# Will this change to a Trainium2 kernel pass its check?

The kernel runs 3 model parts in a row (sana, mpt1b, qwenmoe) on the 8 cores of one Trainium2 chip. It is written with Tile and Bass and kept as a source tree under src/, which a build step joins into one file. The check builds it, runs it in the instruction-level simulator with the race detector on, and compares the outputs with a reference. The source before the change passes.

## The change

~~~diff
--- a/src/common/ln_cols.py
+++ b/src/common/ln_cols.py
@@ -74,8 +74,8 @@
     nc.vector.tensor_scalar(square, mv[:, i, 1:2], EPS[0], None, ALU.add).then_inc(v, 1)
     nc.gpsimd.wait_ge(v, 2 * (s.tiles + i) + 2)
     inverse_root_on_pool(k, b[s.tag + "r"][:, i : i + 1], square).then_inc(k.sem("mid_p"), 1)
-def scale_weight(k, s, chunks, gain):
+def scale_weight(k, engine, chunks, gain):
     for j, w in enumerate(chunks):
         g = k.buf["cols"][:, gain + j : gain + j + 1]
-        k.nc.gpsimd.tensor_scalar(w, w, g, None, ALU.mult).then_inc(k.sem("mid_g"), 1)
+        engine.tensor_scalar(w, w, g, None, ALU.mult).then_inc(k.sem("mid_g"), 1)
 
--- a/src/mpt1b/ln_mid.py
+++ b/src/mpt1b/ln_mid.py
@@ -18,8 +18,7 @@
     b = k.buf
     ln_cols.turn(k, NORM, i, b["m.zs"], b["m.h2O"][:, i, :])
     gather_rows(k, b["m.h2T"][:, i].rearrange("p (r g) f -> p r (g f)", g=2), b["m.h2O"][:, i, :], arrival(k, "mh2", i))
-def scale_weight(k):
-    for j in range(4):
-        k.nc.gpsimd.wait_ge(filled(k, f"m.up{j}"), 16)
-        ln_cols.scale_weight(k, NORM, [k.buf[f"m.up{j}"][:, c, :] for c in range(4)], G_M + 4 * j)
+def scale_weight(k, j):
+    k.nc.vector.wait_ge(filled(k, f"m.up{j}"), 16)
+    ln_cols.scale_weight(k, k.nc.vector, [k.buf[f"m.up{j}"][:, c, :] for c in range(4)], G_M + 4 * j)
 
--- a/src/sana/up.py
+++ b/src/sana/up.py
@@ -7,7 +7,6 @@
 from src.common.stream import filled
 from src.sana.config import B_M, B_UP, BIAS, BLOCKS, BROW_PARTS, CHUNKS, COLS, F_UP, G_M, UP
 from src.sana.dense import product
-from src.sana.ln_mid import NORM
 from src.sana.plan import COL_PARTS, COL_RESTS
 def clear(k):
     k.nc.vector.memset(k.buf["hidR"][:], 0.0)
@@ -25,7 +24,7 @@
     nc.scalar.wait_ge(k.full[SIDE], BIAS + 1)
     nc.scalar.copy(b["bvec"][:], k.bank[SIDE][:, 0:COLS]).then_inc(k.free[SIDE], 1)
     nc.gpsimd.wait_ge(k.full[SIDE], BIAS + 1)
-    ln_cols.scale_weight(k, NORM, [w[:, c, :] for c in range(CHUNKS)], G_M)
+    ln_cols.scale_weight(k, nc.gpsimd, [w[:, c, :] for c in range(CHUNKS)], G_M)
 def step(k, t):
     nc, b, n = k.nc, k.buf, UP + t
     if t == 0:
--- a/src/schedule.py
+++ b/src/schedule.py
@@ -103,8 +103,7 @@
         else:
             alibi.load(k, t - 2)
         project.values(k, t)
-        if t == 0:
-            consts.turn_vectors(k, 1)
+    consts.turn_vectors(k, 1)
     up.prepare(k)
     k.nc.gpsimd.wait_ge(k.sem("door"), 16)
     project.query(k, 0)
@@ -171,7 +170,6 @@
     for i in range(1, 4):
         down.step(k, i)
 def mpt_attention(k):
-    m_ln_mid.scale_weight(k)
     m_ln_in.measure(k, 0)
     m_ln_in.normalize(k, 0)
     pe.warm(k, 24, 4)
@@ -184,13 +182,16 @@
         qkv.keys(k, i)
         if i:
             attend.score(k, i - 1)
+            m_ln_mid.scale_weight(k, i - 1)
         if i < 2:
             m_ln_in.turn(k, i + 1)
         qkv.values(k, i)
         qkv.turn(k, i)
         if i:
             attend.mix(k, i - 1)
+    m_ln_mid.scale_weight(k, 2)
     attend.score(k, 2)
+    m_ln_mid.scale_weight(k, 3)
     m_out.step(k, 0)
     q_rows.send_residual(k)
     attend.mix(k, 2)
~~~

## Review

The change moves the MPT scale of the m.up weights from the GpSimd engine to the vector engine and later in mpt_attention, and moves consts.turn_vectors(k, 1) after a loop. Which lines of src/ name mid_g, scale_weight, m.up or turn_vectors?

~~~text
$ grep -rnE 'mid_g|scale_weight|m\.up|turn_vectors' src
src/mpt1b/ln_mid.py:21:def scale_weight(k):
src/mpt1b/ln_mid.py:23:        k.nc.gpsimd.wait_ge(filled(k, f"m.up{j}"), 16)
src/mpt1b/ln_mid.py:24:        ln_cols.scale_weight(k, NORM, [k.buf[f"m.up{j}"][:, c, :] for c in range(4)], G_M + 4 * j)
src/mpt1b/plan.py:69:    up = [(f"m.up{j}", narrow(2 + j), (4, MID), _chunks(w[512 * j : 512 * (j + 1), :]), free[j]) for j in range(4)]
src/mpt1b/up.py:11:        nc.tensor.wait_ge(k.sem("mid_g"), NORM.gains + CHUNKS)
src/mpt1b/up.py:13:    pairs = [(b["m.h2T"][:, i, c, :], b[f"m.up{c // 4}"][:, c % 4, 512 * g : 512 * (g + 1)]) for c in range(CHUNKS)]
src/sana/up.py:28:    ln_cols.scale_weight(k, NORM, [w[:, c, :] for c in range(CHUNKS)], G_M)
src/sana/up.py:32:        nc.tensor.wait_ge(k.sem("mid_g"), CHUNKS)
src/schedule.py:88:    consts.turn_vectors(k, 0)
src/schedule.py:107:            consts.turn_vectors(k, 1)
src/schedule.py:174:    m_ln_mid.scale_weight(k)
src/common/consts.py:63:def turn_vectors(k, part):
src/common/ln_cols.py:77:def scale_weight(k, s, chunks, gain):
src/common/ln_cols.py:80:        k.nc.gpsimd.tensor_scalar(w, w, g, None, ALU.mult).then_inc(k.sem("mid_g"), 1)
~~~

The change touches three places in src/schedule.py. In what order does the schedule issue the steps around the first of them?

~~~text
$ cat -n src/schedule.py | sed -n '60,139p'
60	    consts.fill(k)
61	    plan.clear_chunks(k)
62	    ln_in.load(k, 0, k.nc.scalar)
63	    consts.load_tables(k)
64	    consts.load_vectors(k, 0)
65	    k.core = k.nc.sync.partition_id()
66	    k.head0 = plan.first_column(k.nc.sync, k.core)
67	    k.nc.sync.wait_ge(k.sem("chunks"), 2)
68	    stream.issue(k, loads[0:1])
69	    ln_in.load(k, 1, k.nc.sync)
70	    stream.issue(k, loads[1:2])
71	    k.nc.gpsimd.wait_ge(k.sem("chunks"), 2)
72	    k.nc.gpsimd.wait_ge(stream.filled(k, "sana.wv"), 16 * plan.HEAD_PARTS)
73	    plan.load_rests(k)
74	    for t in (2, 3):
75	        ln_in.load(k, t, k.nc.sync)
76	    stream.issue(k, loads[2:3])
77	    out.load(k)
78	    out.add_bias(k)
79	    stream.issue(k, loads[3:])
80	def sana_attention(k):
81	    acts.use(k, acts.LOG_EXP)
82	    state.clear(k)
83	    ln_mid.clear(k)
84	    up.clear(k)
85	    ln_in.measure(k, 0)
86	    consts.cast_tables(k)
87	    ln_in.normalize(k, 0)
88	    consts.turn_vectors(k, 0)
89	    ln_in.turn(k, 0)
90	    ln_in.measure(k, 1)
91	    consts.load_vectors(k, 1)
92	    dense.load_rows(k)
93	    pe.warm(k, 20, 1)
94	    for t in range(4):
95	        project.keys(k, t)
96	        if t < 3:
97	            ln_in.normalize(k, t + 1)
98	            ln_in.turn(k, t + 1)
99	        if t == 2:
100	            ln_mid.share_means(k)
101	        if t < 2:
102	            ln_in.measure(k, t + 2)
103	        else:
104	            alibi.load(k, t - 2)
105	        project.values(k, t)
106	        if t == 0:
107	            consts.turn_vectors(k, 1)
108	    up.prepare(k)
109	    k.nc.gpsimd.wait_ge(k.sem("door"), 16)
110	    project.query(k, 0)
111	    state.gather(k)
112	    project.query(k, 1)
113	    project.turn_query(k, 0)
114	    mix.attend(k, 0)
115	    project.query(k, 2)
116	    mix.turn(k, 0)
117	    project.turn_query(k, 1)
118	    mix.attend(k, 1)
119	    project.query(k, 3)
120	    mix.turn(k, 1)
121	    project.turn_query(k, 2)
122	    mix.attend(k, 2)
123	    project.turn_query(k, 3)
124	    mix.turn(k, 2)
125	    mix.attend(k, 3)
126	    mix.turn(k, 3)
127	    ln_mid.put_means(k)
128	    alibi.make(k)
129	def sana_mlp(k):
130	    acts.use(k, acts.GELU)
131	    keys.turn(k, 0)
132	    pe.warm(k, 10, 4)
133	    out.step(k, 0)
134	    m_ln_mid.share_means(k)
135	    out.step(k, 1)
136	    ln_mid.turn(k, 0)
137	    out.share(k, 0)
138	    out.step(k, 2)
139	    ln_mid.turn(k, 1)
~~~

The schedule moves turn_vectors part 1 from after project.values at t = 0 to after the whole loop, just before up.prepare, and spreads the m.up scale between the attend steps. Hazards to test: columns read before part 1 writes them, PSUM bank counts or PE order, a blocked queue, and mid_g counts. What does consts.turn_vectors write and wait for?

~~~text
$ cat -n src/common/consts.py | sed -n '1,80p'
1	import numpy as np
2	from src.common.arena import SIDE
3	from src.common.kit import BF, F32, P
4	from src.common.pe import flip
5	VECTORS = (
6	    (("sana_g_a", 0, 2240), ("sana_b_a", 18, 2240)),
7	    (("sana_g_m", 36, 0), ("sana_b_m", 54, 0), ("mpt1b_g_a", 72, 2048), ("mpt1b_g_m", 88, 2048), ("qwenmoe_g_a", 104, 2048)),
8	)
9	FIRST, ROWS, PARTS = (0, 36), (36, 84), (4, 11)
10	BUFFERS = {
11	    "ident": ("keep", 0, (P, P), BF),
12	    "ones": ("keep", 256, (P, P), BF),
13	    "cols": ("keep", 512, (P, 120), F32),
14	    "eps": ("keep", 992, (P, 4), F32),
15	    "vecs0": ("work", 30208, (ROWS[0], P), BF),
16	    "vecs1": ("work", 29952, (ROWS[1], P), BF),
17	    "smask": ("keep", 1120, (P, 132), BF),
18	    "delta": ("keep", 17504, (P, 16, 16), BF),
19	    "pick": ("keep", 18016, (P, 16), BF),
20	    "tables": ("work", 27808, (P, 532), F32),
21	}
22	EPS = (1e-5, 1e-6, -0.5)
23	def tables(k):
24	    heads, one = np.arange(P) // 32, np.eye(16)
25	    same = np.concatenate([heads[:, None] == heads[None, :], heads[:, None] == np.arange(4)[None, :]], axis=1)
26	    columns = [np.eye(P), same, np.tile(one.reshape(1, -1), (P, 1)), np.tile(one, (8, 1))]
27	    k.table["tables"] = k.nc.inline_tensor(np.concatenate(columns, axis=1).astype(np.float32), name="tables")
28	def fill(k):
29	    nc, b = k.nc, k.buf
30	    for part in range(2):
31	        last = nc.vector.memset(b[f"vecs{part}"][:], 0.0)
32	    last.then_inc(k.sem("const"), 1)
33	    nc.vector.memset(b["ones"][:], 1.0)
34	    for i, e in enumerate(EPS):
35	        last = nc.vector.memset(b["eps"][:, i : i + 1], e)
36	    last.then_inc(k.sem("const"), 1)
37	def load_vectors(k, part):
38	    nc, rows = k.nc, k.buf[f"vecs{part}"]
39	    nc.scalar.wait_ge(k.sem("const"), 1)
40	    for name, column, length in VECTORS[part]:
41	        row, whole, source = column - FIRST[part], length // P, k.ins[name]
42	        parts = [(rows[row : row + whole, :], source[0 : whole * P].rearrange("(k p) -> k p", p=P))]
43	        if not length:
44	            per = source.rearrange("(r f) -> r f", r=8)
45	            parts = [(rows[row + g : row + 16 : 2, :], per[:, P * g : P * (g + 1)]) for g in range(2)]
46	            for h, w in ((0, 16), (1, 8)):
47	                out = rows[row + 16 + h : row + 17 + h, :].rearrange("o (r p) -> o r p", r=8)[:, :, 0:w]
48	                parts.append((out, per[:, 256 + 16 * h : 256 + 16 * h + w].unsqueeze(0)))
49	        if length % P:
50	            parts.append((rows[row + whole : row + whole + 1, 0 : length % P], source[whole * P : length].unsqueeze(0)))
51	        for out, in_ in parts:
52	            nc.scalar.dma_start(out=out, in_=in_).then_inc(k.sem(f"vecs{part}"), 16)
53	def load_tables(k):
54	    k.nc.scalar.dma_start(out=k.buf["tables"][:], in_=k.table["tables"][:, :]).then_inc(k.sem("tables"), 16)
55	def cast_tables(k):
56	    nc, b = k.nc, k.buf
57	    nc.vector.wait_ge(k.sem("tables"), 16)
58	    at = 0
59	    for name, width in (("ident", P), ("smask", 132), ("delta", 256), ("pick", 16)):
60	        out = b[name][:].rearrange("p a c -> p (a c)") if name == "delta" else b[name][:]
61	        nc.vector.tensor_copy(out, b["tables"][:, at : at + width]).then_inc(k.sem("cast"), 1)
62	        at += width
63	def turn_vectors(k, part):
64	    nc, b = k.nc, k.buf
65	    nc.tensor.wait_ge(k.sem("cast"), 1)
66	    nc.tensor.wait_ge(k.sem(f"vecs{part}"), 16 * PARTS[part])
67	    bank, n = k.bank[SIDE][:].bitcast(BF), ROWS[part]
68	    if part:
69	        nc.tensor.wait_ge(k.free[SIDE], part)
70	    flip(nc, bank, [b[f"vecs{part}"][:, :]], b["ident"]).then_inc(k.full[SIDE], 1)
71	    nc.vector.wait_ge(k.full[SIDE], part + 1)
72	    out = b["cols"][:, FIRST[part] : FIRST[part] + n]
73	    nc.vector.tensor_copy(out, bank[:, 0:n]).then_inc(k.free[SIDE], 1)
~~~

Inside up.prepare in src/sana/up.py the change alters only an argument of the scale_weight call. Which bank counts and columns does prepare wait for after turn_vectors part 1?

~~~text
$ cat -n src/sana/up.py | sed -n '1,70p'
1	from src.common import ln_cols
2	from src.common.arena import SIDE
3	from src.common.exchange import arrival
4	from src.common.kit import ACT, ALU, P
5	from src.common.outbox import post, turn_out
6	from src.common.pe import chain
7	from src.common.stream import filled
8	from src.sana.config import B_M, B_UP, BIAS, BLOCKS, BROW_PARTS, CHUNKS, COLS, F_UP, G_M, UP
9	from src.sana.dense import product
10	from src.sana.ln_mid import NORM
11	from src.sana.plan import COL_PARTS, COL_RESTS
12	def clear(k):
13	    k.nc.vector.memset(k.buf["hidR"][:], 0.0)
14	def prepare(k):
15	    nc, b, w = k.nc, k.buf, k.buf["sana.wup"]
16	    nc.vector.tensor_copy(b["bcol"][:], b["cols"][:, B_M : B_M + CHUNKS]).then_inc(k.sem("bcol"), 1)
17	    nc.tensor.wait_ge(k.sem("bcol"), 1)
18	    nc.tensor.wait_ge(filled(k, "sana.wup"), 16 * COL_PARTS)
19	    nc.tensor.wait_ge(k.sem("rest.sana.wup"), 16 * COL_RESTS)
20	    nc.tensor.wait_ge(k.sem("brow"), 16 * BROW_PARTS)
21	    nc.tensor.wait_ge(k.free[SIDE], BIAS)
22	    pairs = [(b["bcol"][:, c : c + 1].to_broadcast([P, P]), w[:, c, :]) for c in range(CHUNKS)]
23	    pairs.append((b["ones"][0:1, :], b["brow"][0:1, B_UP : B_UP + COLS]))
24	    chain(nc, k.bank[SIDE][:, 0:COLS], pairs).then_inc(k.full[SIDE], 1)
25	    nc.scalar.wait_ge(k.full[SIDE], BIAS + 1)
26	    nc.scalar.copy(b["bvec"][:], k.bank[SIDE][:, 0:COLS]).then_inc(k.free[SIDE], 1)
27	    nc.gpsimd.wait_ge(k.full[SIDE], BIAS + 1)
28	    ln_cols.scale_weight(k, NORM, [w[:, c, :] for c in range(CHUNKS)], G_M)
29	def step(k, t):
30	    nc, b, n = k.nc, k.buf, UP + t
31	    if t == 0:
32	        nc.tensor.wait_ge(k.sem("mid_g"), CHUNKS)
33	    nc.tensor.wait_ge(arrival(k, "h2", t), 32)
34	    acc = product(k, n, t, "h2T", "sana.wup", COL_PARTS)
35	    ut = b["ut"][:, t % 2, :]
36	    nc.vector.wait_ge(k.sem("mid_p"), t + 1)
37	    if t >= 2:
38	        nc.vector.wait_ge(k.sem("up_h"), t - 1)
39	    nc.vector.wait_ge(k.full[n % 4], n // 4 + 1)
40	    nc.vector.scalar_tensor_tensor(ut, acc, b["midr"][:, t : t + 1], b["bvec"][:], ALU.mult, ALU.add).then_inc(k.free[n % 4], 1)
41	    if t >= 2:
42	        m = F_UP[t - 2]
43	        nc.scalar.wait_ge(k.full[4 + m % 3], m // 3 + 1)
44	    nc.scalar.wait_ge(k.free[n % 4], n // 4 + 1)
45	    nc.scalar.activation(b["hs"][:, t % 2, 0:COLS], ut, ACT.Gelu_apprx_tanh).then_inc(k.sem("up_h"), 1)
46	def turn(k, t):
47	    nc, b = k.nc, k.buf
48	    m = F_UP[t]
49	    nc.tensor.wait_ge(k.sem("up_h"), t + 1)
50	    bank = turn_out(k, m, b["hs"][:, t % 2, :], BLOCKS)
51	    nc.vector.wait_ge(k.full[4 + m % 3], m // 3 + 1)
52	    nc.vector.tensor_copy(b["hidO"][:, t, :], bank[:, 0:256])
53	    nc.vector.tensor_copy(b["hidR"][0:24, t, :], bank[0:24, 256:384]).then_inc(k.free[4 + m % 3], 1)
54	    nc.gpsimd.wait_ge(k.free[4 + m % 3], m // 3 + 1)
55	    post(k, b["hidT"], b["hidO"], b["hidR"], "hid", t)
56	def wait_input(k, engine):
57	    for t in range(4):
58	        engine.wait_ge(arrival(k, "h2", t), 32)
~~~

The first grep showed a wait on mid_g in src/mpt1b/up.py line 11. Does that wait cover every scaled chunk and the engine that now scales them?

~~~text
$ cat -n src/mpt1b/up.py | sed -n '1,50p'
1	from src.common.exchange import arrival
2	from src.common.kit import ACT, BF, P
3	from src.common.pe import chain, flip
4	from src.mpt1b.config import CHUNKS, F_UP, UP
5	from src.mpt1b.ln_mid import NORM
6	def step(k, i, g):
7	    nc, b, n = k.nc, k.buf, UP[i][g]
8	    if g == 0:
9	        nc.tensor.wait_ge(arrival(k, "mh2", i), 16)
10	    if i == 0:
11	        nc.tensor.wait_ge(k.sem("mid_g"), NORM.gains + CHUNKS)
12	    nc.tensor.wait_ge(k.free[n % 4], n // 4)
13	    pairs = [(b["m.h2T"][:, i, c, :], b[f"m.up{c // 4}"][:, c % 4, 512 * g : 512 * (g + 1)]) for c in range(CHUNKS)]
14	    chain(nc, k.bank[n % 4][:, :], pairs).then_inc(k.full[n % 4], 1)
15	    if i:
16	        m = F_UP[i - 1][g]
17	        nc.scalar.wait_ge(k.full[4 + m % 3], m // 3 + 1)
18	    nc.scalar.wait_ge(k.full[n % 4], n // 4 + 1)
19	    root = b["mmidr"][:, i : i + 1]
20	    nc.scalar.wait_ge(k.sem("mid_p"), NORM.tiles + i + 1)
21	    nc.scalar.activation(b["m.hid"][:, g, :], k.bank[n % 4][:, :], ACT.Gelu_apprx_tanh, scale=root).then_inc(k.free[n % 4], 1)
22	def turn(k, i, g):
23	    nc, b, n, m = k.nc, k.buf, UP[i][g], F_UP[i][g]
24	    bank = k.bank[4 + m % 3][:].bitcast(BF)
25	    nc.tensor.wait_ge(k.free[n % 4], n // 4 + 1)
26	    nc.tensor.wait_ge(k.free[4 + m % 3], m // 3)
27	    flip(nc, bank, [b["m.hid"][:, g, P * j : P * (j + 1)] for j in range(4)], b["ident"]).then_inc(k.full[4 + m % 3], 1)
28	    nc.vector.wait_ge(k.full[4 + m % 3], m // 3 + 1)
29	    out = b["m.hidT"][:, i, 4 * g : 4 * g + 4, :].rearrange("p r f -> p (r f)")
30	    nc.vector.tensor_copy(out, bank[:, 0:512]).then_inc(k.free[4 + m % 3], 1)
~~~

The first grep placed the m.up loads at line 69 of src/mpt1b/plan.py. Where does m.up lie, and what frees its memory before the loads?

~~~text
$ cat -n src/mpt1b/plan.py | sed -n '1,80p'
1	from src.common.kit import BF, F32, P
2	from src.common.stream import NARROW, narrow
3	from src.mpt1b.config import CHUNKS, COLS, DIM, DOWN_PARTS, MID, QK, TILES, V
4	from src.sana import config as sana
5	CORE = ("core_a", "core_b", "hbm")
6	SHARDS = {
7	    "mpt1b_w_q": (None, CORE), "mpt1b_w_k": (None, CORE), "mpt1b_w_v": (None, CORE), "mpt1b_w_o": (None, CORE),
8	    "mpt1b_w_up": (None, CORE), "mpt1b_w_down": (CORE, None), "mpt1b_slope": (CORE,),
9	}
10	BUFFERS = {
11	    "m.h": ("a", 0, (P, TILES, CHUNKS, P), BF),
12	    "m.mixT": ("b", 4608, (P, TILES, CHUNKS, P), BF),
13	    "m.h2T": ("a", 0, (P, TILES, CHUNKS, P), BF),
14	    "m.res": ("keep", 4832, (P, TILES, COLS), BF),
15	    "m.x1": ("keep", 7072, (P, TILES, COLS), F32),
16	    "m.alibi": ("keep", 13120, (P, 2, 384), F32),
17	    "m.slope": ("keep", 16192, (P, 2), BF),
18	    "m.neg": ("keep", 17472, (P, 2), F32),
19	    "mmidst": ("keep", 16224, (P, TILES, 1, 6), F32),
20	    "mmidgot": ("keep", 16320, (P, TILES, 8, 6), F32),
21	    "mlnst": ("keep", 16896, (P, TILES, 4, 6), F32),
22	    "mlnmv": ("keep", 17184, (P, TILES, 2), F32),
23	    "mlntmp": ("keep", 17216, (P, TILES), F32),
24	    "mlnr": ("keep", 17248, (P, TILES), F32),
25	    "mmidmv": ("keep", 17280, (P, TILES, 2), F32),
26	    "mmidtmp": ("keep", 17312, (P, TILES), F32),
27	    "mmidr": ("keep", 17344, (P, TILES), F32),
28	    "mmidws": ("work", 34720, (P, CHUNKS), F32),
29	    "mmidwm": ("work", 34784, (P, CHUNKS), F32),
30	    "mmidwb": ("work", 34848, (P, CHUNKS), F32),
31	    "mmidwg": ("work", 34912, (P, 8, CHUNKS), F32),
32	    "mmidmean": ("work", 35456, (P, TILES), F32),
33	    "m.max": ("keep", 17376, (P, 6), F32),
34	    "m.sum": ("keep", 17408, (P, 6), F32),
35	    "m.inv": ("keep", 17440, (P, 6), F32),
36	    "m.qkT": ("work", 0, (P, 4, TILES * P), BF),
37	    "m.v": ("work", 3072, (P, TILES, COLS), BF),
38	    "m.s": ("work", 4608, (P, 2, 384), F32),
39	    "m.p": ("work", 7680, (P, 2, 384), BF),
40	    "m.pT": ("work", 9216, (P, 2, 384), BF),
41	    "m.mixO": ("work", 10976, (P, TILES, COLS), BF),
42	    "m.zs": ("work", 14048, (P, 2, COLS), BF),
43	    "m.h2O": ("work", 15200, (P, TILES, COLS), BF),
44	    "m.z": ("work", 24736, (P, 2, DIM), BF),
45	    "m.gap": ("work", 24736, (P, 2, 384), F32),
46	    "m.qk": ("work", 32928, (P, 2, 512), BF),
47	}
48	MLP_BUFFERS = {
49	    "m.part": ("b", 0, (P, TILES, DIM), BF),
50	    "m.got": ("ring", NARROW, (P, 2, 8, COLS), BF),
51	    "m.y1_0": ("a", 0, (P, 8, COLS), BF),
52	    "m.y1_1": ("a", 4096, (P, 8, COLS), BF),
53	    "m.ys": ("work", 12512, (P, TILES, COLS), BF),
54	    "m.hid": ("work", 32928, (P, 2, 512), BF),
55	    "m.hidT": ("work", 16736, (P, TILES, 8, P), BF),
56	    "m.y1_2": ("a", 8192, (P, 8, COLS), BF),
57	}
58	def _chunks(source):
59	    return lambda slot: [(slot[:, :, 0 : source.shape[1]], source.rearrange("(c p) n -> p c n", p=P))]
60	def _pieces(source, n):
61	    width = DIM // n
62	    rows = source.rearrange("(c p) n -> p c n", p=P)
63	    return lambda slot: [(slot[:, :, width * j : width * (j + 1)], rows[:, :, width * j : width * (j + 1)]) for j in range(n)]
64	def loads(k):
65	    i, square, more, w = k.ins, (CHUNKS, COLS), (CHUNKS, COLS + 2), k.ins["mpt1b_w_up"]
66	    places = {"v": (10, None), "q": (0, sana.KV + 6), "k": (1, sana.KV + 7), "o": (11, None)}
67	    first = [(f"m.w{n}", narrow(j), more if n == "o" else square, _chunks(i[f"mpt1b_w_{n}"][:, :]), after) for n, (j, after) in places.items()]
68	    free = (sana.QUERY + 3, sana.OUT + 3, sana.OUT + 3, sana.UP + 3)
69	    up = [(f"m.up{j}", narrow(2 + j), (4, MID), _chunks(w[512 * j : 512 * (j + 1), :]), free[j]) for j in range(4)]
70	    w = i["mpt1b_w_down"]
71	    places = (narrow(6), narrow(7), ("work", 24736), narrow(0))
72	    free = (sana.DOWN + 3, sana.DOWN + 3, V[1], QK[2])
73	    down = [(f"m.down{j}", places[j], (2, DIM), _pieces(w[COLS * j : COLS * (j + 1), :], DOWN_PARTS[j]), free[j]) for j in range(4)]
74	    return first, up, down
~~~

The order of bank use is one thing to test for the move of turn_vectors. Which lines of src/ name the bank number SIDE, the count BIAS, the part counts COL_PARTS and COL_RESTS, or cols?

~~~text
$ grep -rnE 'SIDE|BIAS|COL_PARTS|COL_RESTS|"cols"|VECS' src
src/mpt1b/down.py:1:from src.common.arena import SIDE
src/mpt1b/down.py:34:    total = k.bank[SIDE][:, 0:COLS]
src/mpt1b/down.py:36:    nc.tensor.wait_ge(k.free[SIDE], REDUCE + i)
src/mpt1b/down.py:37:    chain(nc, total, [(b["ident"][:, :], b["m.got"][:, i % 2, r, :]) for r in range(8)]).then_inc(k.full[SIDE], 1)
src/mpt1b/down.py:38:    nc.vector.wait_ge(k.full[SIDE], REDUCE + i + 1)
src/mpt1b/down.py:39:    nc.vector.tensor_tensor(b["m.ys"][:, i, :], total, b["m.x1"][:, i, :], op=ALU.add).then_inc(k.free[SIDE], 1)
src/mpt1b/down.py:40:    nc.gpsimd.wait_ge(k.free[SIDE], REDUCE + i + 1)
src/mpt1b/config.py:13:TURN, REDUCE, SIDE_END = 4, 7, 10
src/mpt1b/attend.py:1:from src.common.arena import SIDE
src/mpt1b/attend.py:9:    nc.tensor.wait_ge(k.free[SIDE], TURN + i + 1)
src/mpt1b/qkv.py:2:from src.common.arena import SIDE
src/mpt1b/qkv.py:16:        nc.scalar.wait_ge(k.full[SIDE], TURN + i - 1)
src/mpt1b/qkv.py:34:    nc.tensor.wait_ge(k.free[SIDE], TURN + i)
src/mpt1b/qkv.py:35:    bank = k.bank[SIDE][:].bitcast(BF)
src/mpt1b/qkv.py:36:    flip(nc, bank, [b["m.qk"][:, i % 2, P * g : P * (g + 1)] for g in range(4)], b["ident"]).then_inc(k.full[SIDE], 1)
src/mpt1b/qkv.py:37:    nc.vector.wait_ge(k.full[SIDE], TURN + i + 1)
src/mpt1b/qkv.py:39:    nc.vector.tensor_copy(out, bank[:, 0:512].rearrange("p (g f) -> p g f", g=4)).then_inc(k.free[SIDE], 1)
src/qwenmoe/config.py:13:BIAS_PARTS, ANGLE_PARTS = 3, 2
src/qwenmoe/project.py:1:from src.common.arena import SIDE
src/qwenmoe/project.py:6:from src.qwenmoe.config import ANGLE_PARTS, BIAS_PARTS, CHUNKS, COLS, QK, RMS, ROWS, TOKENS, V
src/qwenmoe/project.py:16:    k.nc.sync.wait_ge(k.free[SIDE], REDUCE + 1)
src/qwenmoe/project.py:28:    nc.vector.wait_ge(k.sem("q.bias"), 16 * BIAS_PARTS)
src/qwenmoe/rows.py:47:    gain = b["cols"][:, G_A : G_A + CHUNKS].unsqueeze(2).to_broadcast([P, CHUNKS, TOKENS])
src/sana/down.py:5:from src.sana.plan import COL_PARTS
src/sana/down.py:10:    acc = product(k, n, t, "hidT", "sana.wdown", COL_PARTS, B_DOWN)
src/sana/mix.py:1:from src.common.arena import SIDE
src/sana/mix.py:9:        nc.tensor.wait_ge(k.free[SIDE], STATE + 1)
src/sana/config.py:12:BIAS, STATE, SIDE_END = 2, 3, 4
src/sana/state.py:1:from src.common.arena import SIDE
src/sana/state.py:7:    nc, b, bank = k.nc, k.buf, k.bank[SIDE]
src/sana/state.py:10:    nc.tensor.wait_ge(k.free[SIDE], STATE)
src/sana/state.py:17:    last.then_inc(k.full[SIDE], 1)
src/sana/state.py:19:    nc.vector.wait_ge(k.full[SIDE], STATE + 1)
src/sana/state.py:24:    last.then_inc(k.free[SIDE], 1)
src/sana/plan.py:112:HEAD_PARTS, OUT_PARTS, COL_PARTS = 3, 4, 2
src/sana/plan.py:113:OUT_RESTS, COL_RESTS = 8, 9
src/sana/ln_in.py:2:from src.common.arena import SIDE
src/sana/ln_in.py:19:            engine.wait_ge(k.free[SIDE], 1)
src/sana/dense.py:5:from src.sana.plan import COL_RESTS, OUT_RESTS
src/sana/dense.py:10:    nc.tensor.wait_ge(k.sem("rest." + weight), 16 * (OUT_RESTS if repeated else COL_RESTS))
(67 lines in all)
~~~

Part 1 of turn_vectors ends with a vector tensor_copy into cols (consts.py lines 72 and 73), and up.prepare now follows with a vector tensor_copy out of cols (sana/up.py line 16), with no wait between in those lines. The same-engine read after write on cols is a hazard if the vector engine is pipelined without order of its own. Which pages of docs/ speak of accesses on one engine?

~~~text
$ grep -rnE 'same engine|same-engine|race detector|pipelin|in order|program order' docs
(library or docs, not printed)
~~~

The list of uses showed that src/sana/ln_in.py line 19 waits on free of the SIDE bank. Which steps of the input norm wait on that bank?

~~~text
$ cat -n src/sana/ln_in.py | sed -n '1,75p'
1	from src.common import ln_rows
2	from src.common.arena import SIDE
3	from src.common.kit import P
4	from src.sana.config import B_A, DIM, G_A, LN_IN
5	FIRST = ((range(0, 6), False), (range(6, 12), True), (range(12, 18), False))
6	OTHER = ((range(0, 5), True), (range(5, 10), True), (range(10, 18), False))
7	NORM = ln_rows.RowNorm("ln", 0, 448, 0, LN_IN, (FIRST, OTHER, OTHER, OTHER), DIM, G_A, B_A)
8	def load(k, t, queue):
9	    rows = k.ins["sana_x"][t * P : (t + 1) * P, :]
10	    queue.dma_start(out=k.buf["x"][:, t, :], in_=rows).then_inc(k.sem(f"x{t}"), 16)
11	def measure(k, t):
12	    k.nc.vector.wait_ge(k.sem(f"x{t}"), 16)
13	    ln_rows.measure(k, NORM, t, k.buf["x"][:, t, :])
14	def normalize(k, t):
15	    ln_rows.normalize(k, NORM, t, k.buf["x"][:, t, :], k.buf["x"][:, t, :])
16	def turn(k, t):
17	    if t == 0:
18	        for engine in (k.nc.scalar, k.nc.vector):
19	            engine.wait_ge(k.free[SIDE], 1)
20	    ln_rows.turn(k, NORM, t, k.buf["x"][:, t, :], k.buf["h"][:, t])
~~~

docs/trainium-docs/engines/02-vector-engine.md, lines 331 to 351, takes up consecutive instructions of the vector engine that no wait separates, and gives a model of when one is held. Ahead of the loop, ln_in.turn at t = 0 waits on free of SIDE before it reads columns of part 0 (ln_in.py line 19). When exactly is a vector instruction held?

~~~text
$ cat -n docs/trainium-docs/engines/02-vector-engine.md | sed -n '311,372p'
(library or docs, not printed)
~~~

The normalize and turn steps of the row norm are candidates between the old place of turn_vectors part 1 and prepare. Which vector instructions and waits do they contain?

~~~text
$ cat -n src/common/ln_rows.py | sed -n '1,80p'
1	from dataclasses import dataclass
2	from src.common.kit import ACT, ALU, BF, P
3	from src.common.norm import inverse_root, stats
4	from src.common.pe import flip
5	@dataclass(frozen=True)
6	class RowNorm:
7	    tag: str
8	    tiles: int
9	    piece: int
10	    eps: int
11	    first: int
12	    groups: tuple
13	    width: int
14	    gain: int
15	    bias: int | None
16	def measure(k, s, i, rows):
17	    nc, b = k.nc, k.buf
18	    v, a = k.sem("ln_v"), k.sem("ln_a")
19	    mv = b[s.tag + "mv"]
20	    stats(nc, b[s.tag + "st"][:, i], rows, s.piece).then_inc(v, 1)
21	    nc.vector.wait_ge(v, 2 * (s.tiles + i) + 1)
22	    nc.vector.bn_aggr(mv[:, i, :], b[s.tag + "st"][:, i].rearrange("p c s -> p (c s)")).then_inc(v, 1)
23	    nc.scalar.wait_ge(v, 2 * (s.tiles + i) + 2)
24	    out, scratch = b[s.tag + "r"][:, i : i + 1], b[s.tag + "tmp"][:, i : i + 1]
25	    inverse_root(nc, out, scratch, mv[:, i, 1:2], b["eps"][:, s.eps : s.eps + 1], a, 2 * (s.tiles + i))
26	def normalize(k, s, i, rows, out):
27	    nc, b = k.nc, k.buf
28	    nc.vector.wait_ge(k.sem("ln_a"), 2 * (s.tiles + i) + 2)
29	    mean, root = b[s.tag + "mv"][:, i, 0:1], b[s.tag + "r"][:, i : i + 1]
30	    nc.vector.tensor_scalar(out, rows, mean, root, ALU.subtract, ALU.mult).then_inc(k.sem("ln_z"), 1)
31	def turn(k, s, i, rows, h):
32	    nc, b = k.nc, k.buf
33	    nc.tensor.wait_ge(k.sem("ln_z"), s.tiles + i + 1)
34	    for g, (chunks, by_act) in enumerate(s.groups[i]):
35	        m = s.first + 3 * i + g
36	        bank = k.bank[4 + m % 3][:].bitcast(BF)
37	        if m >= 3:
38	            nc.tensor.wait_ge(k.free[4 + m % 3], m // 3)
39	        blocks = [rows[:, P * c : min(P * (c + 1), s.width)] for c in chunks]
40	        flip(nc, bank, blocks, b["ident"]).then_inc(k.full[4 + m % 3], 1)
41	        engine = nc.scalar if by_act else nc.vector
42	        engine.wait_ge(k.full[4 + m % 3], m // 3 + 1)
43	        for j, c in enumerate(chunks):
44	            w = blocks[j].shape[1]
45	            out, source = h[0:w, c, :], bank[0:w, P * j : P * (j + 1)]
46	            gain = b["cols"][0:w, s.gain + c : s.gain + c + 1]
47	            bias = None if s.bias is None else b["cols"][0:w, s.bias + c : s.bias + c + 1]
48	            if by_act:
49	                last = nc.scalar.activation(out, source, ACT.Identity, bias=0.0 if bias is None else bias, scale=gain)
50	            elif bias is None:
51	                last = nc.vector.tensor_scalar(out, source, gain, None, ALU.mult)
52	            else:
53	                last = nc.vector.tensor_scalar(out, source, gain, bias, ALU.mult, ALU.add)
54	        last.then_inc(k.free[4 + m % 3], 1)
55	def wait_turned(k, s, i):
56	    for g in range(3):
57	        m = s.first + 3 * i + g
58	        k.nc.tensor.wait_ge(k.free[4 + m % 3], m // 3 + 1)
~~~

A load waiting on MPT attention ahead of m.up could block the vector engine. What order does src/schedule.py give the loads?

~~~text
$ cat -n src/schedule.py | sed -n '1,60p'
1	from contextlib import ExitStack
2	from src.common import acts, consts, exchange, pe, stream
3	from src.common.arena import open_arena, place
4	from src.common.kit import Kit, P
5	from src.common.section import section
6	from src.mpt1b import alibi, attend, qkv
7	from src.mpt1b import config as mpt
8	from src.mpt1b import down as m_down
9	from src.mpt1b import ln_in as m_ln_in
10	from src.mpt1b import ln_mid as m_ln_mid
11	from src.mpt1b import out as m_out
12	from src.mpt1b import plan as m_plan
13	from src.mpt1b import up as m_up
14	from src.qwenmoe import attend as q_attend
15	from src.qwenmoe import keys
16	from src.qwenmoe import out as q_out
17	from src.qwenmoe import plan as q_plan
18	from src.qwenmoe import project as q_project
19	from src.qwenmoe import rows as q_rows
20	from src.sana import dense, down, ln_in, ln_mid, mix, out, plan, project, state, up
21	ROW_SENDS = (2 + 4 * 8) + (1 + 3 * 3) + 3
22	SENDS = (2 + 4 * 8) + (2 + 3 * 5) + 4
23	def store_rows(k, out, t, name):
24	    k.nc.sync.dma_start(out=k.outs[out][t * P : (t + 1) * P, :], in_=name.rearrange("p r c -> p (r c)"))
25	def run(tc, ins, outs):
26	    with ExitStack() as stack:
27	        k = Kit(tc, ins, outs)
28	        open_arena(stack, k)
29	        consts.tables(k)
30	        alibi.table(k)
31	        for buffers in (consts.BUFFERS, plan.BUFFERS, m_plan.BUFFERS, m_plan.MLP_BUFFERS, q_plan.EARLY_BUFFERS, q_plan.BUFFERS):
32	            place(k, buffers)
33	        first = plan.loads(k)
34	        m_first, m_ups, m_downs = m_plan.loads(k)
35	        q_keys, q_first, q_last = q_plan.loads(k)
36	        stream.place_loads(k, [*first, *m_first, *q_keys, *m_ups, *m_downs, *q_first, *q_last])
37	        with section(k, "rows"):
38	            sana_loads(k, [*first, *q_keys, *m_first])
39	            sana_attention(k)
40	            sana_mlp(k)
41	            for i in range(3):
42	                m_ln_in.keep_residual(k, i)
43	            stream.issue(k, [*m_ups, *m_downs])
44	            mpt_attention(k)
45	            mpt_mlp(k)
46	            q_rows.wait_parts(k, k.nc.sync)
47	            stream.issue(k, q_first)
48	        for t in range(4):
49	            store_rows(k, 0, t, k.buf[f"y0_{t}"])
50	        with section(k, "tokens"):
51	            qwen_attention(k, q_last)
52	        for i in range(2):
53	            store_rows(k, 1, i, k.buf[f"m.y1_{i}"])
54	        with section(k, "decode"):
55	            last_rows(k)
56	        store_rows(k, 1, 2, k.buf["m.y1_2"])
57	        k.nc.sync.dma_start(out=outs[2][:, :], in_=k.buf["q.y2"][:].rearrange("t r c -> t (r c)"))
58	def sana_loads(k, loads):
59	    exchange.open_doors(k)
60	    consts.fill(k)
~~~

The schedule issues m_ups before m_downs at line 43 and none of the four m.up loads has a bank count from MPT attention, so the vector waits on them do not close a cycle. On cols, by the held rule nothing holds the bcol copy behind the cols copy.

## Verdict

1. The change moves turn_vectors part 1 directly before up.prepare, and moves the m.up scale from GpSimd to the vector engine.
2. m.up loads: plan.py line 68 frees them by sana banks, and schedule.py line 43 issues them ahead of m_downs. The vector wait is for 16, one part each. No cycle was found.
3. mid_g: mpt1b/up.py line 11 waits for the total, NORM.gains + CHUNKS. The wait for the sana CHUNKS (sana/up.py line 32) precedes the products that vector work in up.step waits for, so the later vector increments cannot meet it.
4. SIDE counts keep their order: 1, then BIAS = 2, then STATE = 3.
5. cols: consts.py line 73 writes columns 36 to 119 on vector. Before, the ln_v wait of measure (ln_rows.py line 21) and others lay between it and the bcol copy.
6. Now sana/up.py line 16 reads columns 54 to 71 on vector as the next instruction, with no wait on free[SIDE]. PE waits for BIAS only afterwards.
7. All start quadrants are 0 and there is no pointer scalar, so by the model on the vector page the read is not held. This likely fires as a data race.

Forecast: data race.

## The check

~~~text
tile_stack_sana_mpt1b_qwenmoe.py: 42 modules, 1751 lines
E   concourse.bass_interp.WorkerRaceCondition: Worker process crashed during simulation: 1 (exit code 1), 2 (exit code 1), 3 (exit code 1), 4 (exit code 1), 5 (exit code 1), 6 (exit code 1), 7 (exit code 1), 8 (exit code 1)
E   Worker 1 raised bass_rust.RaceCondition: Single-core race (core 0)
E   READ(timed_kernel/cols_96) without proper synchronization with prior op WRITE(timed_kernel/cols_96) which is DVE instruction #89, but this READ is only synchronized with DVE instructions through #86.
E   Prior Instruction I-817 : DVE TensorCopy wait:S[full7]>=2 out=[dt.float32@timed_kernel/cols_96_set+36:[[120, 128], [1, 84]]] in=[dt.bfloat16@bank7_set:[[1024, 128], [1, 84]]]  update:S[free7]++1 layer=timed_kernel
E   Current Instruction I-818 : DVE TensorCopy out=[dt.bfloat16@timed_kernel/bcol_134_set:[[18, 128], [1, 18]]] in=[dt.float32@timed_kernel/cols_96_set+54:[[120, 128], [1, 18]]]  update:S[bcol]++1 layer=timed_kernel
E   Prior WRITE AP: PhysicalAccessPattern(ap=[[120, 128], [1, 84]], offset=36, dtype=dt.float32, dynamic_ap_info=None, memref='timed_kernel/cols_96', memsetref='timed_kernel/cols_96_set', shape_register=None, bass_ap=None)
E   Current READ AP: PhysicalAccessPattern(ap=[[120, 128], [1, 18]], offset=54, dtype=dt.float32, dynamic_ap_info=None, memref='timed_kernel/cols_96', memsetref='timed_kernel/cols_96_set', shape_register=None, bass_ap=None)
E   Shadow view of prior WRITE:441
E   Shadow view of current READ:442
E   Prior Instruction Traceback:
E     File "test_sim_stack_sana_mpt1b_qwenmoe.py", line 1161, in test_tile_stack_sana_mpt1b_qwenmoe
E       _rtest()
E     File "test_sim_stack_sana_mpt1b_qwenmoe.py", line 867, in test_tile_stack_sana_mpt1b_qwenmoe
E       _ret = tile_stack_sana_mpt1b_qwenmoe_kernel(tc, ins, outs)
E     File "src/main.py:8, in tile_stack_sana_mpt1b_qwenmoe_kernel
E       schedule__run(tc, ins, outs)
E     File "src/schedule.py:39, in schedule__run
E       schedule__sana_attention(k)
E     File "src/schedule.py:106, in schedule__sana_attention
E       common_consts__turn_vectors(k, 1)
E     File "src/common/consts.py:73, in common_consts__turn_vectors
E       nc.vector.tensor_copy(out, bank[:, 0:n]).then_inc(k.free[common_arena__SIDE], 1)
E   Current Instruction Traceback:
E     File "test_sim_stack_sana_mpt1b_qwenmoe.py", line 1161, in test_tile_stack_sana_mpt1b_qwenmoe
E       _rtest()
E     File "test_sim_stack_sana_mpt1b_qwenmoe.py", line 867, in test_tile_stack_sana_mpt1b_qwenmoe
E       _ret = tile_stack_sana_mpt1b_qwenmoe_kernel(tc, ins, outs)
E     File "src/main.py:8, in tile_stack_sana_mpt1b_qwenmoe_kernel
E       schedule__run(tc, ins, outs)
E     File "src/schedule.py:39, in schedule__run
E       schedule__sana_attention(k)
E     File "src/schedule.py:107, in schedule__sana_attention
E       sana_up__prepare(k)
E     File "src/sana/up.py:15, in sana_up__prepare
E       nc.vector.tensor_copy(b["bcol"][:], b["cols"][:, sana_config__B_M : sana_config__B_M + sana_config__CHUNKS]).then_inc(k.sem("bcol"), 1)
E   caused by RuntimeError: in instruction I-818: OpDebugInfo(OpDebugInfoData { op_name: None, tensorizer_id: None, filename: Some("tile_stack_sana_mpt1b_qwenmoe.py"), lineno: Some(1430), bass_funcname: Some("sana_up__prepare"), kernel_name: Some("test_tile_stack_sana_mpt1b_qwenmoe:timed_kernel"), 
E   (The other workers' errors are in this exception's `raised`, and on stderr.)
1 failed
~~~

## Finding the cause

The check reported the pair of step 6: instruction I-818 reads cols for bcol while I-817, the write of columns 36 to 119, is unproven, on the same vector engine. A wait for BIAS, which is 2, on free of SIDE is the count that the write itself reaches. Does the kernel pass with that wait ahead of the copy?

The message names the READ of cols by the vector copy into bcol (I-818, src/sana/up.py line 15, columns 54 to 71) against the vector copy I-817 (src/common/consts.py line 73), which writes columns 36 to 119 and raises free[SIDE]. Nothing stands between them, and the read is proven only through DVE instruction 86, while the writer is 89. Before the change turn_vectors(k, 1) ran at t = 0 of the loop, and later vector waits such as the ln_v wait in measure stood between. Moving the call to the line before up.prepare in src/schedule.py left no such wait between the two copies. The tensor engine's wait for free[SIDE] at BIAS comes after the bcol copy and orders nothing for it. The writer brings free[SIDE] to 2, which is BIAS.

~~~diff
--- a/src/sana/up.py
+++ b/src/sana/up.py
@@ -12,6 +12,7 @@
     k.nc.vector.memset(k.buf["hidR"][:], 0.0)
 def prepare(k):
     nc, b, w = k.nc, k.buf, k.buf["sana.wup"]
+    nc.vector.wait_ge(k.free[SIDE], BIAS)
     nc.vector.tensor_copy(b["bcol"][:], b["cols"][:, B_M : B_M + CHUNKS]).then_inc(k.sem("bcol"), 1)
     nc.tensor.wait_ge(k.sem("bcol"), 1)
     nc.tensor.wait_ge(filled(k, "sana.wup"), 16 * COL_PARTS)
~~~

The check likely passes. The vector wait is met by the cols copy just ahead of it, so it cannot block, and the third increment of free[SIDE] comes only after the bias product, which itself waits for bcol. The moved m.up scale likely shows no further race.

~~~text
tile_stack_sana_mpt1b_qwenmoe.py: 42 modules, 1752 lines
Relative error of output 0 in the simulator: 2.815e-03
Relative error of output 1 in the simulator: 4.233e-03
Relative error of output 2 in the simulator: 5.200e-03
1 passed
~~~

## Why

The change moves consts.turn_vectors(k, 1) in src/schedule.py to just before up.prepare. The vector copy in src/common/consts.py that writes columns 36 to 119 of cols is then followed directly by the vector copy in src/sana/up.py that reads columns 54 to 71 into bcol, and no wait separates the two. The race detector reported this pair as a RaceCondition: the write was DVE instruction 89, the read was synchronized with DVE only through 86. With a vector wait for free[SIDE] at BIAS, a count the cols copy reaches, added ahead of the bcol copy, the check passed with both moves in place. In these runs, the bcol read failed directly behind the cols write, and held where a vector wait met by that write or by later vector work stood between.

Read before the verdict: src/schedule.py:60-139, src/common/consts.py:1-80, src/sana/up.py:1-70, src/mpt1b/up.py:1-50, src/mpt1b/plan.py:1-80, src/sana/ln_in.py:1-75, docs/trainium-docs/engines/02-vector-engine.md:311-372, src/common/ln_rows.py:1-80, src/schedule.py:1-60.
